# Will this change to a Trainium2 kernel pass its check?

The kernel runs 3 model parts in a row (llama1b, internvit, internlm) on the 8 cores of one Trainium2 chip. It is written with Tile and Bass and kept as a source tree under src/, which a build step joins into one file. The check builds it, runs it in the instruction-level simulator with the race detector on, and compares the outputs with a reference. The source before the change passes.

## The change

~~~diff
--- a/src/common/exchange.py
+++ b/src/common/exchange.py
@@ -39,7 +39,7 @@
                 g.sem_inc(sent.sem, 16)
         e.at[name, "got"], e.at[name, "sent"] = got.raise_by(ARRIVALS), sent.raise_by(16)
         own = e.gate("own_" + name, tensors)
-        e.act.wait(*after)
-        e.nc.scalar.dma_start(out=out[0], in_=src).then_inc(own.sem, 16)
+        e.sp.wait(*after)
+        e.nc.sync.dma_start(out=out[0], in_=src).then_inc(own.sem, 16)
         e.at[name, "own"] = own.raise_by(16)
 
--- a/src/common/stream.py
+++ b/src/common/stream.py
@@ -14,9 +14,11 @@
             self.n += 1
             e.sp.wait(*marks)
             gate = e.gate(f"load{self.n}", [self.tensors[s]])
-            for out, src in parts(self.tensors[s]):
+            for i, (out, src) in enumerate(parts(self.tensors[s])):
+                if i and key == "w_q":
+                    gate = e.gate(f"load{self.n}b", [self.tensors[s]])
                 e.nc.sync.dma_start(out=out, in_=src).then_inc(gate.sem, 16)
-                self.mark[key] = gate.raise_by(16)
+                self.mark[key] = self.mark[key, i] = gate.raise_by(16)
             self.slot_of[key] = s
             self.touched.add(s)
     def tensor(self, key):
--- a/src/llama/front.py
+++ b/src/llama/front.py
@@ -34,9 +34,8 @@
     b = e.banks.next(pe)
     wq = view(e.stream.tensor("w_q"), [16, 256])
     wkv = view(e.stream.tensor("w_kv"), [2, 16, 64])
-    pe.wait(e.stream.mark["w_q"])
     for k in range(16):
-        pe.wait(e.at["xT", t, k // 8])
+        pe.wait(e.at["xT", t, k // 8], e.stream.mark["w_q", k // 8])
         nc.tensor.matmul(out=b.f[:, 0:256], lhsT=a.xT[:, t % 2, k, :], rhs=wq[:, k, :], start=k == 0, stop=k == 15)
     pe.wait(e.stream.mark["w_kv"])
     for k in range(16):
--- a/src/llama/plan.py
+++ b/src/llama/plan.py
@@ -14,7 +14,7 @@
     w = lambda name: ins["llama1b_w_" + name]
     out = [
         x_tile(ins, 0),
-        ("w_q", lambda s: [(view(s, [16, 256]), features(w("q")[:, :], 16))]),
+        ("w_q", lambda s: [(view(s, [16, 256])[:, 8 * i : 8 * i + 8], features(w("q")[:, :], 16)[:, 8 * i : 8 * i + 8]) for i in range(2)]),
         ("w_kv", lambda s: [(view(s, [16, 64], 1024 * i), features(w(c)[:, :], 16)) for i, c in enumerate("kv")]),
         *(x_tile(ins, t) for t in range(1, 6)),
         ("w_o", lambda s: [(view(s, [2, 2048]), blocks(w("o")[:, :]))]),
--- a/src/schedule.py
+++ b/src/schedule.py
@@ -30,7 +30,7 @@
 LAYER2 = """
     Q0 Q1 v0 S0 S1 D0 M0 D1 S2 T0 D2 M1 S3 T1 M2 D3 S4 D4 V0 M3 T2 V1 M4 T3 X0 X1 V2 W0 W1 X2 T4 V3 W2 V4 X3 X4 W3 W4 N0 R4 P0 N1 R5 P1
     U0 R6 G0 U1 Z0 Y2 Y3 Y0 y0 G1 z0 G2 Y1"""
-LAYER3 = "G3 G4 K0 K1 Z1 Z2"
+LAYER3 = "K0 K1 Z1 Z2"
 LAST = "J0 J1 O0 O1"
 def run(tc, ins, outs):
     e = Env(tc, ins, outs)
@@ -44,14 +44,14 @@
     with section(e, "internvit"):
         late(e, LAYER2)
         e.exchange.to_rank0("y0", y0, a.y0[0:112, :], [y0, a.y0], [e.at["y0_all"]])
+        late(e, "G3 G4")
     store(e, pid, 0, y0)
     with section(e, "internlm"):
         late(e, LAYER3)
         e.exchange.to_rank0("y1", y1, a.y1[0:112, :], [y1, a.y1], [e.at["y1", i] for i in range(3)])
-    store(e, pid, 1, y1)
-    with section(e, "last"):
         late(e, LAST)
         e.exchange.to_rank0("y2", y2, a.y2[16:32, :], [y2, a.y2], [e.at["y2", side, q] for side in range(2) for q in range(2)])
+    store(e, pid, 1, y1)
     nc.sync.dma_start(out=outs[2][:, :].rearrange("(c i) n -> c i n", i=16), in_=y2[0:6], cond=pid < 1)
 def late(e, order):
     a = e.arena
@@ -74,6 +74,7 @@
         if step == "W4":
             iv_attention.send(e, 3, 5)
             e.stream.release("w2_qkvo", e.at["part2", 4, "pe"], e.at["qkv2", 1])
+        if step == "P0":
             e.exchange.credit("part2 free", [a.h3Tb[:]], [e.at[o, "sent"] for o in ("o20", "o21", "o23")])
         if step == "R6":
             for j in range(0, 8, 2):
@@ -123,8 +124,9 @@
     e.at["hTB free"] = (e.pe.sem, e.pe.count)
     e.nc.scalar.preload_act_table_set("natural_log_exp_and_others")
 def store(e, pid, i, y):
-    for t in range(i, 6):
-        r = first_row(t)
-        dst = e.outs[i][128 * (t - i) : 128 * (t - i) + 128, :].rearrange("(c i) n -> c i n", i=16)
-        e.nc.sync.dma_start(out=dst, in_=y[:, r : r + 16, :], cond=pid < 1)
+    for lo, hi in ((i, 3), (3, 6)):
+        dst = e.outs[i][128 * (lo - i) : 128 * (hi - i), :].rearrange("(t c r) n -> c t r n", c=8, r=16)
+        r = first_row(lo)
+        src = y[:, r : r + 16 * (hi - lo), :].rearrange("c (t r) n -> c t r n", r=16)
+        e.nc.sync.dma_start(out=dst, in_=src, cond=pid < 1)
 
~~~

## Review

The diff reorders steps, moves exchange and store calls and merges a section in src/schedule.py. Which sections, releases, credits and stores surround the moved lines in that file, and what does the section call of the diff's hunk wrap?

~~~text
$ cat -n src/schedule.py | sed -n '1,80p'
1	from src.common import consts
2	from src.common.env import Env
3	from src.common.names import BF
4	from src.common.sections import section
5	from src.common.rows import first_row
6	from src.internlm import front as lm_front
7	from src.internlm import mlp as lm_mlp
8	from src.internlm import plan as lm_plan
9	from src.internvit import attention as iv_attention
10	from src.internvit import front as iv_front
11	from src.internvit import middle as iv_middle
12	from src.internvit import mlp as iv_mlp
13	from src.internvit import plan as iv_plan
14	from src.internvit import tail as iv_tail
15	from src.llama import attention, front, middle, mlp, plan, tail
16	STEPS = {"F": front.turn, "Q": front.project, "R": front.rotary, "H": front.heads, "S": attention.scores, "D": attention.maxima, "M": attention.max_rows,
17	         "T": attention.weights, "V": attention.values, "X": attention.mix_columns, "W": attention.output,
18	         "A": middle.residual, "E": middle.scale, "B": middle.spread}
19	ATTEND1 = """
20	    F0 Q0 F1 R0 F2 Q1 H0 F3 S0 R1 Q2 D0 H1 R2 Q3 M0 H2 F4 R3 S1 T0 D1 Q4 H3 M1 S2 T1 D2 V0 R4 M2 V1 X0 S3 D3 T2 X1 W0 V2 W1 X2 M3 W2
21	    H4 F5 S4 Q5 D4 R5 A0 T3 H5 M4 E0 S5 D5 T4 B0 V3 M5 V4 X3 T5 X4 W3 V5 W4 X5 W5"""
22	LATE = {
23	    "L": tail.left, "a": tail.sum_left, "n": iv_front.norm, "p": iv_front.spread, "R": tail.right, "Y": tail.sum_right,
24	    "Q": iv_front.project, "v": iv_front.value_rows, "S": iv_attention.scores, "D": iv_attention.maxima, "M": iv_attention.max_rows,
25	    "T": iv_attention.weights, "V": iv_attention.values, "X": iv_attention.mix_columns, "W": iv_attention.output,
26	    "N": iv_middle.norm, "P": iv_middle.spread, "U": iv_mlp.up, "G": iv_mlp.down, "Z": iv_tail.run,
27	    "y": lm_front.norm, "z": lm_front.spread, "K": lm_mlp.up, "J": lm_mlp.down, "O": lm_mlp.rows_out,
28	}
29	HAND_OVER = "L1 L2 L3 L4 a0 n0 L5 R0 p0 R1 a1 n1 R2 p1 R3"
30	LAYER2 = """
31	    Q0 Q1 v0 S0 S1 D0 M0 D1 S2 T0 D2 M1 S3 T1 M2 D3 S4 D4 V0 M3 T2 V1 M4 T3 X0 X1 V2 W0 W1 X2 T4 V3 W2 V4 X3 X4 W3 W4 N0 R4 P0 N1 R5 P1
32	    U0 R6 G0 U1 Z0 Y2 Y3 Y0 y0 G1 z0 G2 Y1"""
33	LAYER3 = "G3 G4 K0 K1 Z1 Z2"
34	LAST = "J0 J1 O0 O1"
35	def run(tc, ins, outs):
36	    e = Env(tc, ins, outs)
37	    nc, a = tc.nc, e.arena
38	    pid = nc.sync.partition_id()
39	    y0, y1, y2 = (nc.dram_tensor(n, s, BF) for n, s in (("y0_all", [8, 112, 2048]), ("y1_all", [8, 112, 1024]), ("y2_all", [8, 16, 2048])))
40	    with section(e, "llama"):
41	        llama_attention(e, pid)
42	        llama_mlp(e)
43	        late(e, HAND_OVER)
44	    with section(e, "internvit"):
45	        late(e, LAYER2)
46	        e.exchange.to_rank0("y0", y0, a.y0[0:112, :], [y0, a.y0], [e.at["y0_all"]])
47	    store(e, pid, 0, y0)
48	    with section(e, "internlm"):
49	        late(e, LAYER3)
50	        e.exchange.to_rank0("y1", y1, a.y1[0:112, :], [y1, a.y1], [e.at["y1", i] for i in range(3)])
51	    store(e, pid, 1, y1)
52	    with section(e, "last"):
53	        late(e, LAST)
54	        e.exchange.to_rank0("y2", y2, a.y2[16:32, :], [y2, a.y2], [e.at["y2", side, q] for side in range(2) for q in range(2)])
55	    nc.sync.dma_start(out=outs[2][:, :].rearrange("(c i) n -> c i n", i=16), in_=y2[0:6], cond=pid < 1)
56	def late(e, order):
57	    a = e.arena
58	    table = e.nc.scalar.preload_act_table_set
59	    sends = {"L2": lambda: tail.send_left(e, 0), "L5": lambda: tail.send_left(e, 1), "R1": lambda: tail.send_right(e, 0, 2),
60	             "R3": lambda: tail.send_right(e, 2, 4), "W0": lambda: iv_attention.send(e, 0, 1), "W2": lambda: iv_attention.send(e, 1, 3),
61	             "G0": lambda: iv_mlp.send(e, 0, 1), "G2": lambda: iv_mlp.send(e, 1, 3), "G4": lambda: iv_mlp.send(e, 3, 5)}
62	    tables = {"N1": "gelu_apprx_tanh_and_others", "U1": "natural_log_exp_and_others", "y0": "silu_and_others"}
63	    for step in order.split():
64	        i = int(step[1])
65	        LATE[step[0]](e, i)
66	        if step in sends:
67	            sends[step]()
68	        if step in tables:
69	            table(tables[step])
70	        if step in ("R4", "R5", "R6"):
71	            tail.send_right(e, i, i + 1)
72	        if step == "L2":
73	            iv_front.ones(e)
74	        if step == "W4":
75	            iv_attention.send(e, 3, 5)
76	            e.stream.release("w2_qkvo", e.at["part2", 4, "pe"], e.at["qkv2", 1])
77	            e.exchange.credit("part2 free", [a.h3Tb[:]], [e.at[o, "sent"] for o in ("o20", "o21", "o23")])
78	        if step == "R6":
79	            for j in range(0, 8, 2):
80	                e.stream.release(("w_down", j), e.at["down"], e.at["h31", "got"])
~~~

The read shows four sections in run, stores between them, and the part2 free credit in late at step W4, moved by the diff to P0. Line 4 of src/schedule.py imports section from src.common.sections, which the diff re-bounds. What does section do on entry and exit, and to which engines?

~~~text
$ cat -n src/common/sections.py | sed -n '1,60p'
1	from contextlib import contextmanager
2	from src.common.lanes import Gate
3	@contextmanager
4	def section(e, name):
5	    before = {lane.name: lane.count for lane in e.lanes}
6	    e.gates.clear()
7	    e.stream.touched.clear()
8	    e.arena.touched.clear()
9	    done = {}
10	    with e.tc.tile_critical(name=name, done=done):
11	        yield
12	        placed = [t[:] for t in e.arena.touched.values()]
13	        wide = [*placed, e.banks.tensor[:], *(e.stream.tensors[s][:] for s in sorted(e.stream.touched))]
14	        for lane in e.lanes:
15	            if lane.count > before[lane.name]:
16	                end = Gate(e.tc, f"{name}_{lane.name}", [] if lane is e.pool else wide)
17	                lane.wait((lane.sem, lane.count))
18	                lane.eng.sem_inc(end.sem, 1)
19	                done[end.raise_by(1)] = end.tensors
20	        for g in e.gates:
21	            if all(lane.seen.get(g.sem.num, 0) < g.count for lane in e.lanes):
22	                done[g.sem, g.count] = [t[:] for t in g.tensors]
~~~

Lines 10 to 22 show that a section is a tile_critical whose done dict takes, for each lane that advanced inside, a fresh end gate at 1 with the wide tensor list (an empty list for Pool), and the gates whose count no lane has waited for, with their tensors. The diff changes the own-copy lane in src/common/exchange.py. What do to_rank0 and credit there wait on, and on which engine?

~~~text
$ cat -n src/common/exchange.py | sed -n '1,60p'
1	from concourse.replica_groups import get_cc_xor_peer_info
2	from src.common.names import ALL
3	ARRIVALS = 3 * 16 + 4 * 8
4	class Exchange:
5	    def __init__(self, e):
6	        self.e, self.first = e, True
7	    def send(self, name, out, src, tensors, after, repeat=None, rearrange=None, **sizes):
8	        e = self.e
9	        got, sent = e.gate("got_" + name, tensors[:1]), e.gate("sent_" + name, tensors[1:])
10	        e.pool.wait(*after)
11	        extra = dict(bir_kernel_barrier=ALL) if self.first else {}
12	        self.first = False
13	        kind = dict(repeat=repeat) if repeat else dict(rearrange=rearrange)
14	        e.nc.gpsimd.remote_dma_broadcast_einops(out, src, remote_sem=got.sem, local_sem=sent.sem, sizes=sizes or None, **kind, **extra)
15	        e.at[name, "got"] = got.raise_by(16)
16	        e.at[name, "sent"] = sent.raise_by(e.nc.gpsimd.remote_dma_broadcast_local_sem_inc)
17	    def credit(self, name, buffers, after):
18	        e = self.e
19	        gate, sent = e.gate("credit_" + name, []), e.gate("said_" + name, [])
20	        e.pool.wait(*after)
21	        word = e.nc.gpsimd.remote_sem_update_broadcast(gate.sem, sent.sem, replica_group_size=8, release=buffers)
22	        e.at[name] = gate.raise_by(word.ins.remote_sem_inc())
23	        e.at[name, "sent"] = sent.raise_by(word.ins.local_sem_inc())
24	    def to_rank0(self, name, out, src, tensors, after):
25	        e, g = self.e, self.e.nc.gpsimd
26	        got, sent = e.gate("got_" + name, tensors[:1]), e.gate("sent_" + name, tensors[1:])
27	        e.pool.wait(*after)
28	        for arm in g.switch_core_id(n=512):
29	            rank = arm.logical % 8
30	            if rank:
31	                to = get_cc_xor_peer_info(arm.logical, rank, node_id_4=arm.node_id_4)
32	                engines = bin(to.peer_dma_mask).count("1")
33	                assert engines == (16 if rank < 4 else 8)
34	                g.remote_dma(out[rank], src, got.sem, sent.sem, pid=to.peer_pid, routing_id=to.peer_routing_id, dma_engine_mask=to.peer_dma_mask)
35	                g.sem_inc(got.sem, ARRIVALS)
36	                if engines < 16:
37	                    g.sem_inc(sent.sem, 16 - engines)
38	            else:
39	                g.sem_inc(sent.sem, 16)
40	        e.at[name, "got"], e.at[name, "sent"] = got.raise_by(ARRIVALS), sent.raise_by(16)
41	        own = e.gate("own_" + name, tensors)
42	        e.act.wait(*after)
43	        e.nc.scalar.dma_start(out=out[0], in_=src).then_inc(own.sem, 16)
44	        e.at[name, "own"] = own.raise_by(16)
~~~

Lines 17 to 23 show credit waiting on Pool and releasing the buffers it is given, h3Tb in the call at src/schedule.py line 77; lines 41 to 44 show the own copy on Activation, which the diff moves to the sync queue. Hazard: the credit delayed to P0 may say h3Tb is free after writes start. Where are h3Tb, part2 and the credit used?

~~~text
$ grep -rnE 'h3Tb|part2|o20|o21|o23|h31"|h30"|h33"|y0_all|credit\(| free"|\.y0\b|"y0"' src
src/llama/tail.py:16:    e.at["y0 clear"] = e.pool.mark(e.nc.gpsimd.memset(e.arena.y0[32:64, 0:1024], 0.0))
src/llama/tail.py:26:        b.free = e.at["y0", half, q] = dve.mark(nc.vector.tensor_tensor(out=a.y0[rw, cols], in0=b.f[rw, :], in1=a.x1[rw, cols], op=OP.add))
src/llama/tail.py:48:    b.free = e.at["y0_all"] = dve.mark(nc.vector.tensor_tensor(out=a.y0[0:n, out], in0=b.f[0:n, :], in1=a.x1[0:n, out], op=OP.add))
src/internvit/mlp.py:6:    hT, per = (a.h3Tb, 64) if i else (a.h3Ta, 16)
src/internvit/mlp.py:46:    after = [e.at["down2", hi - 1, q] for q in range(2)] + [e.at["h31", "got"] if lo else None]
src/internvit/front.py:9:    free = [e.at["columns", 1], e.at["y0", half, 1]]
src/internvit/front.py:10:    e.at["normed2", half] = norms.normed(e, a.y0, HALF[half], [e.at["y0", half, q] for q in range(2)], free)[1]
src/internvit/front.py:22:    pool.wait(e.at["hTB free"])
src/internvit/attention.py:62:    dve.wait(e.at["mixT2", u], e.at.get(("part2", u - 2, "pe")))
src/internvit/attention.py:70:        m = e.at["part2", u, "pe"] = pe.mark(nc.tensor.matmul(out=b.f[:], lhsT=a.mix2T[:, u % 2], rhs=wo[:, 512 * q : 512 * q + 512], start=True, stop=True))
src/internvit/attention.py:73:        b.free = e.at["part2", u, q] = lane.mark(copy(out=a.part2[:, u, 512 * q : 512 * q + 512], in_=b.f[:]))
src/internvit/attention.py:76:    after = [e.at["part2", hi - 1, q] for q in range(2)] + [e.at["h21", "got"]]
src/internvit/attention.py:77:    e.exchange.send(f"o2{lo}", a.recv2[:, lo:hi, :], a.part2[:, lo:hi, :], [a.recv2, a.part2], after, rearrange="R (S i) t n -> S (R i) t n", i=16)
src/internvit/middle.py:5:PIECES = ([(0, "o20")], [(0, "o20"), (1, "o21"), (2, "o21"), (3, "o23"), (4, "o23")])
src/internvit/middle.py:14:        base = [(a.ident[0:n, 0:n], a.y0[0:n, cols]), (a.ones[0:1, 0:n], a.brow[0:1, cols])]
src/internvit/middle.py:22:    dst, src = (a.h3Tb, a.hs3b) if i else (a.h3Ta, a.hs3a)
src/internvit/middle.py:26:    after = [last, e.at["part2 free"]] if i else [last]
src/schedule.py:39:    y0, y1, y2 = (nc.dram_tensor(n, s, BF) for n, s in (("y0_all", [8, 112, 2048]), ("y1_all", [8, 112, 1024]), ("y2_all", [8, 16, 2048])))
src/schedule.py:46:        e.exchange.to_rank0("y0", y0, a.y0[0:112, :], [y0, a.y0], [e.at["y0_all"]])
src/schedule.py:62:    tables = {"N1": "gelu_apprx_tanh_and_others", "U1": "natural_log_exp_and_others", "y0": "silu_and_others"}
src/schedule.py:76:            e.stream.release("w2_qkvo", e.at["part2", 4, "pe"], e.at["qkv2", 1])
src/schedule.py:77:            e.exchange.credit("part2 free", [a.h3Tb[:]], [e.at[o, "sent"] for o in ("o20", "o21", "o23")])
src/schedule.py:80:                e.stream.release(("w_down", j), e.at["down"], e.at["h31", "got"])
src/schedule.py:81:            e.exchange.credit("hid free", [a.h4T[:], a.recv4[:]], [e.at["down"]])
src/schedule.py:123:    e.at["hTB free"] = (e.pe.sem, e.pe.count)
src/internlm/mlp.py:57:        lane.wait(m, e.at["y0_all"])
src/internlm/front.py:30:    e.exchange.send("h4", a.h4T[:], a.hs4[:].rearrange("p k n -> p (k n)"), [a.h4T, a.hs4], [last, e.at["hid free"]], repeat="R p f -> S p R f")
src/common/arena.py:18:    "y0": (TOP + 10784, [128, 2048], BF),
src/common/arena.py:62:    "part2": (TOP + 36384, [128, 5, 1024], BF),
src/common/arena.py:66:    "h3Tb": (TOP + 36384, [128, 8, 512], BF),
src/common/exchange.py:17:    def credit(self, name, buffers, after):
~~~

The grep shows part2 and h3Tb at the same offset, TOP + 36384, in src/common/arena.py lines 62 and 66, with the credit awaited at src/internvit/middle.py line 26. Hazards: release against part2 reads; G3 and G4 moved against tiles that share memory. Which other offsets overlap, and how does touching an arena name work?

~~~text
$ cat -n src/common/arena.py | sed -n '10,89p'
10	    "gains": (TOP + 960, [128, 80], BF),
11	    "z": (TOP + 1312, [128, 2, 4, 65], BF),
12	    "small": (TOP + 2368, [128, 48], F32),
13	    "eps": (TOP + 2560, [128, 1], F32),
14	    "small2": (TOP + 112832, [128, 64], F32),
15	    "ones": (TOP + 113088, [128, 112], BF),
16	    "x1": (TOP + 2592, [128, 2048], F32),
17	    "own": (TOP + 10784, [128, 2048], BF),
18	    "y0": (TOP + 10784, [128, 2048], BF),
19	    "xn": (TOP + 14880, [128, 2048], BF),
20	    "junk": (TOP + 14880, [128, 2048], BF),
21	    "xn2": (TOP + 14880, [128, 1024], BF),
22	    "brow": (TOP + 16928, [33, 1024], BF),
23	    "hs": (TOP + 18976, [128, 2, 16, 48], BF),
24	    "vecrows": (TOP + 18976, [128, 128], BF),
25	    "hs2a": (TOP + 18976, [128, 8, 32], BF),
26	    "hs2b": (TOP + 19488, [128, 8, 48], BF),
27	    "hs3a": (TOP + 20256, [128, 8, 16], BF),
28	    "hs3b": (TOP + 20512, [128, 8, 64], BF),
29	    "hs4": (TOP + 21536, [128, 16, 16], BF),
30	    "hTA": (TOP + 22048, [128, 8, 768], BF),
31	    "silu": (TOP + 34336, [128, 2, 384], F32),
32	    "pT": (TOP + 37408, [128, 2, 6, 4, 128], BF),
33	    "part": (TOP + 49696, [128, 3, 2048], BF),
34	    "recvA": (TOP + 61984, [128, 3, 2048], BF),
35	    "recvB": (TOP + 74272, [128, 3, 2048], BF),
36	    "xT": (TOP + 86560, [128, 2, 16, 128], BF),
37	    "qT": (TOP + 94752, [128, 4, 768], BF),
38	    "kT": (TOP + 100896, [128, 768], BF),
39	    "v": (TOP + 102432, [128, 6, 65], BF),
40	    "qk": (TOP + 103232, [128, 2, 5, 64], F32),
41	    "rot_a": (TOP + 105792, [128, 5, 64], F32),
42	    "rot_b": (TOP + 107072, [128, 5, 64], F32),
43	    "turned": (TOP + 108352, [128, 2, 5, 64], BF),
44	    "trig": (TOP + 109632, [128, 3, 6, 32], BF),
45	    "mix": (TOP + 110784, [128, 2, 4, 64], BF),
46	    "mixT": (TOP + 111808, [128, 2, 2, 128], BF),
47	    "hTB": (TOP + 37408, [128, 8, 768], BF),
48	    "hid": (TOP + 49696, [128, 8, 768], BF),
49	    "partL": (TOP + 61984, [128, 5, 1024], BF),
50	    "recvL": (TOP + 72224, [128, 5, 1024], BF),
51	    "recvR": (TOP + 22048, [128, 7, 1024], BF),
52	    "flat": (TOP + 91680, [128, 1024], BF),
53	    "h2Ta": (TOP + 36384, [128, 8, 256], BF),
54	    "h2Tb": (TOP + 40480, [128, 8, 384], BF),
55	    "v2": (TOP + 46624, [128, 5, 2, 65], BF),
56	    "v2T": (TOP + 47936, [128, 640], BF),
57	    "mix2": (TOP + 47936, [128, 2, 128], BF),
58	    "mix2T": (TOP + 48448, [128, 2, 128], BF),
59	    "q2T": (TOP + 82464, [128, 2, 640], BF),
60	    "k2T": (TOP + 85024, [128, 2, 640], BF),
61	    "p2T": (TOP + 66080, [128, 2, 10, 128], BF),
62	    "part2": (TOP + 36384, [128, 5, 1024], BF),
63	    "recv2": (TOP + 72224, [128, 5, 1024], BF),
64	    "x1b": (TOP + 87584, [128, 1024], F32),
65	    "h3Ta": (TOP + 93728, [128, 8, 128], BF),
66	    "h3Tb": (TOP + 36384, [128, 8, 512], BF),
67	    "hid2": (TOP + 82464, [128, 4, 640], BF),
68	    "recvM": (TOP + 46624, [128, 1, 1024], BF),
69	    "partM": (TOP + 61984, [128, 5, 1024], BF),
70	    "y1": (TOP + 91680, [128, 1024], BF),
71	    "h4T": (TOP + 49696, [128, 8, 256], BF),
72	    "recv4": (TOP + 53792, [128, 2, 1024], BF),
73	    "part4": (TOP + 57888, [128, 2048], BF),
74	    "hid3T": (TOP + 22048, [128, 8, 96], BF),
75	    "silu3": (TOP + 23584, [128, 2, 384], F32),
76	    "y2": (TOP + 2592, [128, 2048], BF),
77	}
78	LATE = (TOP + 96448, TOP + 104640)
79	END = max(at + (4 if dt is F32 else 2) * prod(shape[1:]) for at, shape, dt in PLAN.values())
80	class Arena:
81	    def __init__(self, nc):
82	        start = -(-nc.sbuf_base // 32) * 32
83	        place = lambda name, at, shape, dt: nc.alloc_sbuf_tensor_at(name, shape, dt, offset=start + at)
84	        self.slots = [place(f"slot{i}", at, [128, SLOT // 2], BF) for i, at in enumerate([*range(0, TOP, SLOT), *LATE])]
85	        self.places, self.touched = {name: place(name, *row) for name, row in PLAN.items()}, {}
86	    def __getattr__(self, name):
87	        tensor = self.touched[name] = self.places[name]
88	        return tensor
~~~

Lines 62 and 66 put part2 (5 x 1024 BF) and h3Tb (8 x 512 BF) on the same start, and lines 86 to 88 show that a name is touched when it is read. Middle.py lines 22 and 26 were printed as the h3Tb sender. How does its spread order Pool sends with the credit once P0 precedes it?

~~~text
$ cat -n src/internvit/middle.py | sed -n '1,40p'
1	from src.common import rows
2	from src.common.names import AF
3	from src.internvit import norms
4	ROWS = (slice(0, 32), slice(0, 112))
5	PIECES = ([(0, "o20")], [(0, "o20"), (1, "o21"), (2, "o21"), (3, "o23"), (4, "o23")])
6	def norm(e, i):
7	    nc, a, act = e.nc, e.arena, e.act
8	    rw = ROWS[i]
9	    n, ready = rw.stop, []
10	    e.pe.wait(e.at["fold", 0])
11	    for q in range(2):
12	        cols = slice(512 * q, 512 * q + 512)
13	        b = e.banks.next(e.pe)
14	        base = [(a.ident[0:n, 0:n], a.y0[0:n, cols]), (a.ones[0:1, 0:n], a.brow[0:1, cols])]
15	        act.wait(rows.gather(e, b, [(u + 1, a.recv2[:, u, cols], e.at[name, "got"]) for u, name in PIECES[i]], base))
16	        b.free = act.mark(nc.scalar.activation(out=a.x1b[rw, cols], in_=b.f[rw, :], func=AF.Copy))
17	        ready.append(b.free)
18	    e.at["x1b", i] = b.free
19	    e.at["normed3", i] = norms.normed(e, a.x1b, rw, ready, [e.at["turned2", 1], e.at.get(("turned3", i - 1))])
20	def spread(e, i):
21	    a = e.arena
22	    dst, src = (a.h3Tb, a.hs3b) if i else (a.h3Ta, a.hs3a)
23	    takes = [(32, 48, src[:, :, 0:16]), (64, 112, src[:, :, 16:64])] if i else [(16, 32, src[:])]
24	    last = norms.turned(e, ROWS[i], e.at["normed3", i], "internvit_g_m", "internvit_b_m", takes)
25	    e.at["turned3", i] = (e.pe.sem, e.pe.count)
26	    after = [last, e.at["part2 free"]] if i else [last]
27	    e.exchange.send(f"h3{i}", dst[:], src[:].rearrange("p k n -> p (k n)"), [dst, src], after, repeat="R p f -> S p R f")
~~~

Lines 24 to 27 leave h31 waiting for part2 free after P0, so the credit precedes its reader in LAYER2. Open: moving G3 and G4 inside internvit removes a section entry before their writes, and partM shares TOP + 61984 with partL. Who reads and writes partL, partM, p2T, flat, y1, y2, x1, recvM and silu3?

~~~text
$ grep -rnE 'a\.(partL|partM|p2T|flat|y1|y2|x1|recvM|recvR|silu3|hid3T|part4|recv4|hid2)\b|"sent"|first_row|HALF =|def gate|getattr\(' src
src/llama/tail.py:8:        e.at["left", t, q] = mlp.down(e, t, q, a.partL[:, t - 1, 512 * q : 512 * q + 512])
src/llama/tail.py:12:    e.exchange.send(f"l{half}", a.recvL[:, lo:hi, :], a.partL[:, lo:hi, :], [a.recvL, a.partL], [e.at["left", hi, q] for q in range(2)], rearrange="R (S i) t n -> S (R i) t n", i=16)
src/llama/tail.py:26:        b.free = e.at["y0", half, q] = dve.mark(nc.vector.tensor_tensor(out=a.y0[rw, cols], in0=b.f[rw, :], in1=a.x1[rw, cols], op=OP.add))
src/llama/tail.py:32:        e.at["right", i, q] = mlp.down(e, t, 2 * side + q, a.partL[:, slot, 512 * q : 512 * q + 512], [e.at[sent, "sent"]])
src/llama/tail.py:37:    e.exchange.send(f"r{lo}", a.recvR[:, lo:hi, :], a.partL[:, s : s + hi - lo, :], [a.recvR, a.partL], after, rearrange="R (S i) t n -> S (R i) t n", i=16)
src/llama/tail.py:43:    pieces = [(0, a.recvR[:, 0, cols], got(0))] if q < 2 else [(t, a.recvR[:, t + 1, cols], got(t + 1)) for t in range(6)]
src/llama/tail.py:48:    b.free = e.at["y0_all"] = dve.mark(nc.vector.tensor_tensor(out=a.y0[0:n, out], in0=b.f[0:n, :], in1=a.x1[0:n, out], op=OP.add))
src/llama/mlp.py:23:    dve.wait(mu, bg.free, *(e.at[f"o{t}", "sent"] for t in (3, 4, 5)))
src/llama/attention.py:90:        lane.wait(m, e.at.get((f"o{t - 3}", "sent")))
src/llama/middle.py:11:    e.at["x1_zero"] = e.pool.mark(nc.gpsimd.memset(a.x1[32:64, :], 0.0))
src/llama/middle.py:15:        r = rows.first_row(t)
src/llama/middle.py:29:        b.free = dve.mark(nc.vector.tensor_tensor(out=a.x1[rw, cols], in0=b.f[rw, :], in1=a.own[rw, cols], op=OP.add))
src/llama/middle.py:31:        squared = act.mark(nc.scalar.activation(out=a.junk[rw, cols], in_=a.x1[rw, cols], func=AF.Square, accum_out=sq[:, q : q + 1]))
src/llama/middle.py:48:    e.at["left1", half] = act.mark(nc.scalar.activation(out=a.xn[rw, 0:1024], in_=a.x1[rw, 0:1024], func=AF.Copy, scale=rs))
src/llama/middle.py:49:    e.at["right1", half] = dve.mark(nc.vector.tensor_scalar(out=a.xn[rw, 1024:2048], in0=a.x1[rw, 1024:2048], scalar1=rs, scalar2=None, op0=OP.mult))
src/internvit/tail.py:12:        recv = a.recv2 if i else a.recvM
src/internvit/tail.py:14:        b.free = e.at["y1", i] = dve.mark(nc.vector.tensor_tensor(out=a.y1[rw, cols], in0=b.f[rw, :], in1=a.x1b[rw, cols], op=OP.add))
src/internvit/mlp.py:22:                dst = a.hid2[:, jj, 128 * i : 128 * i + 8 * per].rearrange("p (u r i) -> p r u i", r=8, i=16)
src/internvit/mlp.py:30:    part = a.partM[:, (4, 0, 1, 2, 3)[u], :]
src/internvit/mlp.py:31:    free = [e.at["values2", 4]] if u == 0 else [e.at["r5", "sent"], e.at["r6", "sent"]]
src/internvit/mlp.py:35:            ins = nc.tensor.matmul(out=b.f[:], lhsT=a.hid2[:, j, 128 * u : 128 * u + 128], rhs=w[:, j, 512 * q : 512 * q + 512], start=j == 0, stop=j == 3)
src/internvit/mlp.py:45:    recv, at = (a.recv2, lo) if lo else (a.recvM, 0)
src/internvit/mlp.py:47:    e.exchange.send(f"m{lo}", recv[:, at : at + hi - lo, :], a.partM[:, s : s + hi - lo, :], [recv, a.partM], after, rearrange="R (S i) t n -> S (R i) t n", i=16)
src/internvit/front.py:5:HALF = (slice(0, 48), slice(64, 112))
src/internvit/plan.py:13:    gate = e.gate(ls, [a.flat, a.brow])
src/internvit/plan.py:16:    nc.sync.dma_start(out=a.flat[:], in_=e.ins["internvit_" + ls][:].unsqueeze(0).broadcast_to([128, 1024])).then_inc(gate.sem, 16)
src/internvit/plan.py:23:    pool.wait(pool.mark(nc.gpsimd.tensor_tensor(out=w, in0=w, in1=a.flat[:].unsqueeze(1).broadcast_to([128, n, 1024]), op=OP.mult)))
src/internvit/plan.py:24:    e.at["fold", i] = pool.mark(nc.gpsimd.tensor_tensor(out=row, in0=row, in1=a.flat[32 * i : 32 * i + 1, :], op=OP.mult))
src/internvit/attention.py:35:    act.wait(e.at.get(("values2", u - 2)), e.at["r2", "sent"])
src/internvit/attention.py:43:        b.free = e.at["exp2", u] = act.mark(nc.scalar.activation(out=a.p2T[:, u % 2, b0 : b0 + n], in_=b.f[:, 0 : 128 * n].rearrange("p (b n) -> p b n", n=128), func=AF.Exp, scale=0.125))
src/internvit/attention.py:50:            ins = nc.tensor.matmul(out=b.f[:, 65 * h : 65 * h + 65], lhsT=a.p2T[:, u % 2, 5 * h + r, :], rhs=a.v2[:, r, h, :], start=r == 0, stop=r == 4)
src/schedule.py:5:from src.common.rows import first_row
src/schedule.py:50:        e.exchange.to_rank0("y1", y1, a.y1[0:112, :], [y1, a.y1], [e.at["y1", i] for i in range(3)])
src/schedule.py:54:        e.exchange.to_rank0("y2", y2, a.y2[16:32, :], [y2, a.y2], [e.at["y2", side, q] for side in range(2) for q in range(2)])
src/schedule.py:77:            e.exchange.credit("part2 free", [a.h3Tb[:]], [e.at[o, "sent"] for o in ("o20", "o21", "o23")])
src/schedule.py:81:            e.exchange.credit("hid free", [a.h4T[:], a.recv4[:]], [e.at["down"]])
src/schedule.py:127:        r = first_row(t)
src/internlm/mlp.py:24:    bg.free = act.mark(nc.scalar.activation(out=a.silu3[:, half], in_=bg.f[:, 0:384], func=AF.Silu))
src/internlm/mlp.py:26:    bu.free = e.at["hid3", half] = dve.mark(nc.vector.tensor_tensor(out=a.hid3T[:, 4 * half : 4 * half + 4, :], in0=bu.f[:, 0:384].rearrange("p (j n) -> p j n", j=4), in1=a.silu3[:, half].rearrange("p (j n) -> p j n", j=4), op=OP.mult))
src/internlm/mlp.py:30:    e.at["part4"] = e.pool.mark(e.nc.gpsimd.memset(e.arena.part4[96:128, :], 0.0))
(60 lines in all)
~~~

The grep shows src/internvit/mlp.py lines 30 and 31: partM pieces 2 and 3 serve u 3 and 4, and free names r5 and r6 sends, not r4. src/llama/tail.py line 32 writes partL by slot. Which slots do R4, R5 and R6 use and does a send of another name read pieces 2 and 3?

~~~text
$ cat -n src/llama/tail.py | sed -n '1,50p'
1	from src.common import rows
2	from src.common.names import OP
3	from src.llama import mlp
4	PIECE_SLOT = (0, 1, 2, 3, 0, 0, 1)
5	def left(e, t):
6	    a = e.arena
7	    for q in range(2):
8	        e.at["left", t, q] = mlp.down(e, t, q, a.partL[:, t - 1, 512 * q : 512 * q + 512])
9	def send_left(e, half):
10	    a = e.arena
11	    lo, hi = ((0, 2), (2, 5))[half]
12	    e.exchange.send(f"l{half}", a.recvL[:, lo:hi, :], a.partL[:, lo:hi, :], [a.recvL, a.partL], [e.at["left", hi, q] for q in range(2)], rearrange="R (S i) t n -> S (R i) t n", i=16)
13	def clear(e):
14	    e.pool.wait(e.at["columns", 1])
15	    e.pool.settle()
16	    e.at["y0 clear"] = e.pool.mark(e.nc.gpsimd.memset(e.arena.y0[32:64, 0:1024], 0.0))
17	    e.pool.wait(e.at["y0 clear"])
18	def sum_left(e, half):
19	    nc, a, dve = e.nc, e.arena, e.dve
20	    dve.wait(e.at["y0 clear"])
21	    rw = slice(64 * half, 64 * half + 48)
22	    for q in range(2):
23	        cols = slice(512 * q, 512 * q + 512)
24	        b = e.banks.next(e.pe)
25	        dve.wait(rows.gather(e, b, [(t, a.recvL[:, t - 1, cols], e.at[f"l{half}", "got"]) for t in ((1, 2), (3, 4, 5))[half]]))
26	        b.free = e.at["y0", half, q] = dve.mark(nc.vector.tensor_tensor(out=a.y0[rw, cols], in0=b.f[rw, :], in1=a.x1[rw, cols], op=OP.add))
27	def right(e, i):
28	    a = e.arena
29	    t, side, slot = max(i - 1, 0), min(i, 1), PIECE_SLOT[i]
30	    sent = {0: "l0", 1: "l0", 2: "l1", 3: "l1", 4: "r0", 5: "r4", 6: "r0"}[i]
31	    for q in range(2):
32	        e.at["right", i, q] = mlp.down(e, t, 2 * side + q, a.partL[:, slot, 512 * q : 512 * q + 512], [e.at[sent, "sent"]])
33	def send_right(e, lo, hi):
34	    a = e.arena
35	    s = PIECE_SLOT[lo]
36	    after = [e.at["right", hi - 1, q] for q in range(2)] + [e.at["l1", "got"]]
37	    e.exchange.send(f"r{lo}", a.recvR[:, lo:hi, :], a.partL[:, s : s + hi - lo, :], [a.recvR, a.partL], after, rearrange="R (S i) t n -> S (R i) t n", i=16)
38	def sum_right(e, q):
39	    nc, a, dve = e.nc, e.arena, e.dve
40	    cols = slice(512 * (q % 2), 512 * (q % 2) + 512)
41	    got = lambda i: e.at[{0: "r0", 1: "r0", 2: "r2", 3: "r2", 4: "r4", 5: "r5", 6: "r6"}[i], "got"]
42	    b = e.banks.next(e.pe)
43	    pieces = [(0, a.recvR[:, 0, cols], got(0))] if q < 2 else [(t, a.recvR[:, t + 1, cols], got(t + 1)) for t in range(6)]
44	    dve.wait(rows.gather(e, b, pieces))
45	    n = 16 if q < 2 else 112
46	    out = slice(512 * q, 512 * q + 512)
47	    dve.wait(e.at["normed2", 0], e.at["normed2", 1])
48	    b.free = e.at["y0_all"] = dve.mark(nc.vector.tensor_tensor(out=a.y0[0:n, out], in0=b.f[0:n, :], in1=a.x1[0:n, out], op=OP.add))
~~~

Tail.py line 4 puts r4 and r5 in slot 0, r6 in slot 1, r2 in slots 2 and 3; attention.py line 35 waits r2 sent on act. That closes partM pieces 2 and 3. Open: K and J after the merged boundary. Which waits guard y2, part4, hid3T and silu3 in src/internlm/mlp.py?

~~~text
$ cat -n src/internlm/mlp.py | sed -n '1,64p'
1	from src.common import rows
2	from src.common.names import AF, OP
3	from src.llama.plan import view
4	def up(e, half):
5	    nc, a, pe, act, dve = e.nc, e.arena, e.pe, e.act, e.dve
6	    pe.wait(e.at["h4", "got"])
7	    banks = []
8	    for c in ("gate", "up"):
9	        b = e.banks.next(pe)
10	        for j in range(4):
11	            for k in range(16):
12	                key = ("w3", c, k // 4)
13	                if j == 0:
14	                    pe.wait(e.stream.mark[key])
15	                w = view(e.stream.tensor(key), [4, 1024])[:, k % 4, 512 * half + 128 * j : 512 * half + 128 * j + 128]
16	                ins = nc.tensor.matmul(out=b.f[:, 96 * j : 96 * j + 96], lhsT=w, rhs=a.h4T[:, 0:6, 16 * k : 16 * k + 16], start=k == 0, stop=k == 15)
17	        banks.append((b, pe.mark(ins)))
18	    if half:
19	        for c in ("gate", "up"):
20	            for s in range(4):
21	                e.stream.release(("w3", c, s), banks[1][1])
22	    (bg, mg), (bu, mu) = banks
23	    act.wait(mg)
24	    bg.free = act.mark(nc.scalar.activation(out=a.silu3[:, half], in_=bg.f[:, 0:384], func=AF.Silu))
25	    dve.wait(mu, bg.free)
26	    bu.free = e.at["hid3", half] = dve.mark(nc.vector.tensor_tensor(out=a.hid3T[:, 4 * half : 4 * half + 4, :], in0=bu.f[:, 0:384].rearrange("p (j n) -> p j n", j=4), in1=a.silu3[:, half].rearrange("p (j n) -> p j n", j=4), op=OP.mult))
27	def clear(e):
28	    e.pool.wait(e.at["down"])
29	    e.pool.settle()
30	    e.at["part4"] = e.pool.mark(e.nc.gpsimd.memset(e.arena.part4[96:128, :], 0.0))
31	    e.pool.wait(e.at["part4"])
32	def down(e, side):
33	    nc, a, pe = e.nc, e.arena, e.pe
34	    pe.wait(e.at["hid3", 0], e.at["hid3", 1])
35	    marks = []
36	    for q in (2 * side, 2 * side + 1):
37	        b = e.banks.next(pe)
38	        for j in range(8):
39	            key = ("w3", "down", j // 2)
40	            pe.wait(e.stream.mark[key])
41	            w = view(e.stream.tensor(key), [2, 2048])[:, j % 2, 512 * q : 512 * q + 512]
42	            ins = nc.tensor.matmul(out=b.f[0:96, :], lhsT=a.hid3T[:, j, :], rhs=w, start=j == 0, stop=j == 7)
43	        m = pe.mark(ins)
44	        lane, copy = ((e.act, nc.scalar.copy), (e.dve, nc.vector.tensor_copy))[q % 2]
45	        lane.wait(m, e.at["part4"])
46	        b.free = lane.mark(copy(out=a.part4[0:96, 512 * q : 512 * q + 512], in_=b.f[0:96, :]))
47	        marks.append(b.free)
48	    cols = slice(1024 * side, 1024 * side + 1024)
49	    e.exchange.send(f"d4{side}", a.recv4[:, side, :], a.part4[:, cols], [a.recv4, a.part4], marks, rearrange="R (S i) n -> S (R i) n", i=16)
50	def rows_out(e, side):
51	    nc, a = e.nc, e.arena
52	    for q in range(2):
53	        cols = slice(512 * q, 512 * q + 512)
54	        b = e.banks.next(e.pe)
55	        m = rows.gather(e, b, [(1, a.recv4[:, side, cols], e.at[f"d4{side}", "got"])], [(a.ident[0:32, 0:32], a.y1[0:32, cols])])
56	        lane, copy = ((e.act, nc.scalar.copy), (e.dve, nc.vector.tensor_copy))[q]
57	        lane.wait(m, e.at["y0_all"])
58	        b.free = e.at["y2", side, q] = lane.mark(copy(out=a.y2[0:32, 1024 * side + 512 * q : 1024 * side + 512 * q + 512], in_=b.f[0:32, :]))
~~~

Line 57 guards y2 by y0_all and line 45 part4 by its own mark; lines 25 and 34 guard the reads of silu3 and hid3T by lane marks; but rows_out line 55 has PE read y1 rows 0 to 32 with no y1 mark, formerly behind a section entry. In src/common/rows.py, does gather wait before the base matmul, and what rows does first_row give?

~~~text
$ cat -n src/common/rows.py | sed -n '1,40p'
1	from src.common.names import AF, AXIS, OP
2	def first_row(t):
3	    return 64 * (t // 3) + 16 * (t % 3)
4	def gather(e, bank, pieces, base=()):
5	    nc, a, last = e.nc, e.arena, len(base) + len(pieces) - 1
6	    for i, (lhsT, rhs) in enumerate(base):
7	        nc.tensor.matmul(out=bank.f[0 : lhsT.shape[1], :], lhsT=lhsT, rhs=rhs, start=i == 0, stop=i == last)
8	    n = base[0][0].shape[1] if base else 112
9	    for i, (t, src, *marks) in enumerate(pieces, len(base)):
10	        e.pe.wait(*marks)
11	        r = first_row(t)
12	        ins = nc.tensor.matmul(out=bank.f[0:n, :], lhsT=a.pick[:, 96 - r : 96 - r + n], rhs=src, start=i == 0, stop=i == last)
13	    return e.pe.mark(ins)
14	def columns(e, src, rows, blocks, ready, evacuate):
15	    nc, a, pe = e.nc, e.arena, e.pe
16	    n = rows.stop - rows.start
17	    block = src[:, 0 : 128 * blocks].rearrange("p (f k) -> p k f", k=blocks)
18	    pe.wait(*ready)
19	    for k0 in range(0, blocks, 8):
20	        b = e.banks.next(pe)
21	        for k in range(8):
22	            ins = nc.tensor.transpose(out=b.b[:, 128 * k : 128 * k + n], in_=block[rows, k0 + k, :], identity=a.ident[rows, rows])
23	        b.free = evacuate(b, k0, pe.mark(ins))
24	    return b.free
~~~

Lines 6 to 10 show that gather issues base matmuls before waiting on its pieces, so O0's first read of y1 gets no wait from d40; first_row gives contiguous rows 0 to 48 and 64 to 112, so store addresses agree. Which y1 rows do Z0, Z1 and Z2 write in src/internvit/tail.py?

~~~text
$ cat -n src/internvit/tail.py | sed -n '1,30p'
1	from src.common import rows
2	from src.common.names import OP
3	def run(e, i):
4	    nc, a, pe, dve = e.nc, e.arena, e.pe, e.dve
5	    rw, pieces = ((slice(0, 32), [(0, "m0")]), (slice(32, 64), [(1, "m1")]), (slice(64, 112), [(2, "m1"), (3, "m3"), (4, "m3")]))[i]
6	    n = rw.stop
7	    pe.wait(e.at["fold", 1])
8	    for q in range(2):
9	        cols = slice(512 * q, 512 * q + 512)
10	        b = e.banks.next(pe)
11	        base = [(a.ones[32:33, 0:n], a.brow[32:33, cols])]
12	        recv = a.recv2 if i else a.recvM
13	        dve.wait(rows.gather(e, b, [(u + 1, recv[:, u, cols], e.at[name, "got"]) for u, name in pieces], base), e.at["x1b", 1])
14	        b.free = e.at["y1", i] = dve.mark(nc.vector.tensor_tensor(out=a.y1[rw, cols], in0=b.f[rw, :], in1=a.x1b[rw, cols], op=OP.add))
~~~

Lines 5 and 14 show Z0 writing y1 rows 0 to 32 on the vector lane; Z0 stays in internvit, so O0's read still lies behind the internlm entry. Open: SP waits, the second w_q gate and semaphore reuse. In src/common/lanes.py, how do Gate, wait and seen work?

~~~text
$ cat -n src/common/lanes.py | sed -n '1,75p'
1	class Lane:
2	    def __init__(self, tc, eng, name):
3	        self.eng, self.name, self.sem, self.count, self.seen = eng, name, tc.alloc_semaphore(name), 0, {}
4	    def mark(self, ins):
5	        ins.then_inc(self.sem, 1)
6	        self.count += 1
7	        return self.sem, self.count
8	    def settle(self):
9	        self.wait((self.sem, self.count))
10	    def wait(self, *marks):
11	        for m in marks:
12	            if m is not None and self.seen.get(m[0].num, 0) < m[1]:
13	                self.eng.wait_ge(*m)
14	                self.seen[m[0].num] = m[1]
15	class Gate:
16	    def __init__(self, tc, name, tensors):
17	        self.sem, self.count, self.tensors = tc.alloc_semaphore(name), 0, tensors
18	    def raise_by(self, n):
19	        self.count += n
20	        return self.sem, self.count
~~~

In src/common/lanes.py lines 1 to 20, each Gate allocates its own semaphore, wait is a per-lane threshold cached in seen, so the w_q halves and SP waits are separate. Slot keys in stream.py, bank rotation and the simulator's view of two switch_core_id blocks in one section were not read and stay open. Does the changed kernel pass the check?

## Verdict

1. The diff changes sections, the part2 credit, own-copy queue, w_q load and stores.
2. G3 and G4 lose a section entry. Their partM pieces 2 and 3 were r2's slots (tail.py:4); attention.py:35 waits r2 sent on act before the exp2 writes, which PE reads in turn, and mlp.py:31 waits r5 and r6. G4's send still waits h31 got (mlp.py:46). Closed.
3. The credit moves from W4 to P0. LAYER2 has P0 before P1, and middle.py:26 waits the credit only for i=1, so h3Tb over part2 (arena.py:62, 66) stays guarded; P0's own send does not need it, so no cycle appears.
4. The merged last section: rows_out reads y1 rows 0 to 32 before any wait in gather (rows.py:6-10), the weightiest risk. Those rows come from Z0 (internvit/tail.py:5), which stays in internvit, so the read lies behind the internlm entry; Z1 and Z2 write other rows. y2 lies over x1 and waits y0_all (mlp.py:57). Closed.
5. Own copies wait the same marks on SP (exchange.py:42). Each Gate has its own semaphore (lanes.py:17), so w_q halves cannot mix, and PE waits for each half.
6. first_row (rows.py:3) makes the merged store rows contiguous.
7. Open, weighed as unlikely to fail: slot keys in stream.py, bank rotation, two switch_core_id blocks in one section.

Forecast: passes.

## The check

~~~text
tile_stack_llama1b_internvit_internlm.py: 30 modules, 1263 lines
Relative error of output 0 in the simulator: 4.035e-03
Relative error of output 1 in the simulator: 5.367e-03
Relative error of output 2 in the simulator: 6.604e-03
1 passed
~~~

## What the pass rests on

The check passed with relative errors of 4.035e-03, 5.367e-03 and 6.604e-03, and gave no sign of a failure from bank rotation, slot keys or two switch_core_id blocks. The wait for the second w_q half is new to the diff. In src/llama/front.py, what else does project wait on before reading the last 8 blocks?

~~~text
$ cat -n src/llama/front.py | sed -n '1,58p'
1	from src.common.consts import gain
2	from src.common.norm import inv_sqrt
3	from src.common.names import AF, F32, OP
4	from src.llama.plan import view
5	def trig(e, t):
6	    a = e.arena
7	    gate = e.gate(f"trig{t}", [a.trig])
8	    for i, name in enumerate(("cos", "sin")):
9	        e.nc.scalar.dma_start(out=a.trig[:, i, t], in_=e.ins["llama1b_" + name][128 * t : 128 * t + 128, :]).then_inc(gate.sem, 16)
10	        e.at["trig", t] = gate.raise_by(16)
11	def turn(e, t):
12	    nc, a, pe, act, dve = e.nc, e.arena, e.pe, e.act, e.dve
13	    key = ("x", t)
14	    x = e.stream.tensor(key)[:, 0:2048]
15	    block, loaded = x.rearrange("p (f k) -> p k f", k=16), e.stream.mark[key]
16	    g = gain(e, "llama1b_g_a")
17	    for h in range(2):
18	        b = e.banks.next(pe)
19	        pe.wait(loaded, e.at["ident"])
20	        for k in range(8):
21	            ins = nc.tensor.transpose(out=b.b[:, 128 * k : 128 * k + 128], in_=block[:, 8 * h + k, :], identity=a.ident[:])
22	        turned = pe.mark(ins)
23	        dve.wait(turned, e.at["llama1b_g_a"], e.at.get(("qkv", t - 2)))
24	        b.free = e.at["xT", t, h] = dve.mark(nc.vector.tensor_tensor(
25	            out=a.xT[:, t % 2, 8 * h : 8 * h + 8, :], in0=b.b[:].rearrange("p (k n) -> p k n", n=128),
26	            in1=g[:, 8 * h : 8 * h + 8].unsqueeze(2).broadcast_to([128, 8, 128]), op=OP.mult))
27	    act.wait(loaded)
28	    ss, rs = a.small[:, t : t + 1], a.small[:, 8 + t : 9 + t]
29	    squared = act.mark(nc.scalar.activation(out=a.junk[:], in_=x, func=AF.Square, accum_out=ss))
30	    e.stream.release(key, turned, squared)
31	    e.at["rs", t] = inv_sqrt(e, rs, ss, 1.0 / 2048, squared)
32	def project(e, t):
33	    nc, a, pe, act = e.nc, e.arena, e.pe, e.act
34	    b = e.banks.next(pe)
35	    wq = view(e.stream.tensor("w_q"), [16, 256])
36	    wkv = view(e.stream.tensor("w_kv"), [2, 16, 64])
37	    for k in range(16):
38	        pe.wait(e.at["xT", t, k // 8], e.stream.mark["w_q", k // 8])
39	        nc.tensor.matmul(out=b.f[:, 0:256], lhsT=a.xT[:, t % 2, k, :], rhs=wq[:, k, :], start=k == 0, stop=k == 15)
40	    pe.wait(e.stream.mark["w_kv"])
41	    for k in range(16):
42	        ins = nc.tensor.matmul(out=b.f[:, 256:384], lhsT=a.xT[:, t % 2, k, :], rhs=wkv[:, :, k, :], start=k == 0, stop=k == 15)
43	    e.at["qkv", t] = pe.mark(ins)
44	    if t == 5:
45	        e.stream.release("w_q", e.at["qkv", t])
46	        e.stream.release("w_kv", e.at["qkv", t])
47	    act.wait(e.at["qkv", t], e.at["rs", t], e.at.get(("turned", t - 2)))
48	    rs = a.small[:, 8 + t : 9 + t]
49	    e.at["qk", t] = act.mark(nc.scalar.activation(out=a.qk[:, t % 2], in_=b.f[:, 0:320], func=AF.Copy, scale=rs))
50	    b.free = e.at["v", t] = act.mark(nc.scalar.activation(out=a.v[:, t, 0:64], in_=b.f[:, 320:384], func=AF.Copy, scale=rs))
51	def rotary(e, t):
52	    nc, a, dve, pool = e.nc, e.arena, e.dve, e.pool
53	    qk, ra, rb = a.qk[:, t % 2], a.rot_a, a.rot_b
54	    cos, sin = (a.trig[:, i, t, :] for i in range(2))
55	    pool.wait(e.at["qk", t], e.at["trig", t], e.at.get(("turned", t - 1)))
56	    nc.gpsimd.tensor_tensor(out=rb[:, :, 0:32], in0=qk[:, :, 32:64], in1=sin.unsqueeze(1).broadcast_to([128, 5, 32]), op=OP.mult)
57	    e.at["crossed", t] = pool.mark(nc.gpsimd.tensor_tensor(out=rb[:, :, 32:64], in0=qk[:, :, 0:32], in1=sin.unsqueeze(1).broadcast_to([128, 5, 32]), op=OP.mult))
58	    dve.wait(e.at["qk", t], e.at["trig", t], e.at.get(("turned", t - 1)))
~~~

The passing run left open how src/common/stream.py, changed by the diff, places and gates the two w_q halves. Which gate does each half raise, what does SP wait on before it issues them, and does tensor add any wait for a reader of the slot?

~~~text
$ cat -n src/common/stream.py | sed -n '1,40p'
1	class Stream:
2	    def __init__(self, e, tensors, now):
3	        self.e, self.tensors = e, tensors
4	        self.queue, self.free, self.slot_of, self.mark, self.n = [], [(s, ()) for s in range(now)], {}, {}, 0
5	        self.touched = set()
6	    def want(self, *loads):
7	        self.queue += loads
8	        self.feed()
9	    def feed(self):
10	        e = self.e
11	        while self.queue and self.free:
12	            key, parts = self.queue.pop(0)
13	            s, marks = self.free.pop(0)
14	            self.n += 1
15	            e.sp.wait(*marks)
16	            gate = e.gate(f"load{self.n}", [self.tensors[s]])
17	            for i, (out, src) in enumerate(parts(self.tensors[s])):
18	                if i and key == "w_q":
19	                    gate = e.gate(f"load{self.n}b", [self.tensors[s]])
20	                e.nc.sync.dma_start(out=out, in_=src).then_inc(gate.sem, 16)
21	                self.mark[key] = self.mark[key, i] = gate.raise_by(16)
22	            self.slot_of[key] = s
23	            self.touched.add(s)
24	    def tensor(self, key):
25	        self.touched.add(self.slot_of[key])
26	        return self.tensors[self.slot_of[key]]
27	    def release(self, key, *marks):
28	        self.free.append((self.slot_of[key], marks))
29	        self.feed()
30	    def join(self, slot, *marks):
31	        self.free.append((slot, marks))
32	        self.feed()
~~~

Front.py line 38 holds the wait on the second gate; stream.py lines 15 to 21 add a gate for half 1 only for w_q, and tensor adds no wait. Without half 1's wait, a missing order may surface as RaceCondition or as an uninitialized read. Which of the two checks does the library text put first?

~~~text
$ grep -rnE 'RaceCondition|uninitialized' lib/concourse
(library or docs, not printed)
~~~

The grep does not show which check comes first. Do lines 95 to 170 of lib/concourse/race_detector.pyi say whether a race or an uninitialized read is reported first?

~~~text
$ cat -n lib/concourse/race_detector.pyi | sed -n '95,170p'
(library or docs, not printed)
~~~

Lines 95 to 170 of race_detector.pyi do not say whether a race or an uninitialized read is reported first. The patch makes src/llama/front.py line 38 wait for half 0 alone. Does the check then fail, and under the race detector's own name or the read check's?

The wait on mark w_q, 1 at front.py line 38 guards PE's matmuls k 8 to 15 against the second w_q DMA, which raises its own gate (stream.py lines 18 to 21). Half 0's gate says nothing of that DMA; xT comes from the x load, and w_kv is awaited at line 40, after these matmuls. Without the wait, the first project reads blocks 8 to 15 of the slot while the load may be in flight: a data race, or an uninitialized read if the bytes are still unwritten.

~~~diff
--- a/src/llama/front.py
+++ b/src/llama/front.py
@@ -35,7 +35,7 @@
     wq = view(e.stream.tensor("w_q"), [16, 256])
     wkv = view(e.stream.tensor("w_kv"), [2, 16, 64])
     for k in range(16):
-        pe.wait(e.at["xT", t, k // 8], e.stream.mark["w_q", k // 8])
+        pe.wait(e.at["xT", t, k // 8], e.stream.mark["w_q", 0])
         nc.tensor.matmul(out=b.f[:, 0:256], lhsT=a.xT[:, t % 2, k, :], rhs=wq[:, k, :], start=k == 0, stop=k == 15)
     pe.wait(e.stream.mark["w_kv"])
     for k in range(16):
~~~

The build likely succeeds and the run stops with a RaceCondition data race on the w_q slot, between the second w_q DMA on the sync queue and a PE matmul of the first project step.

~~~text
tile_stack_llama1b_internvit_internlm.py: 30 modules, 1263 lines
E   concourse.bass_interp.WorkerRaceCondition: Worker process crashed during simulation: 1 (exit code 1), 2 (exit code 1), 3 (exit code 1), 4 (exit code 1), 5 (exit code 1), 6 (exit code 1), 7 (exit code 1), 8 (exit code 1)
E   Worker 1 raised bass_rust.RaceCondition: Single-core race (core 0)
E   READ(timed_kernel/slot1_95) without proper synchronization with prior op WRITE(timed_kernel/slot1_95) that updates load2b to 16, but this READ only waited on load2b >= 0. The prior op is SDMA packets on HWDGE queue of SP (qSPDynamicHW) engines 0,1,2,3,4,5,6,7,8,9,10,11,12,13,14,15 (#2 on engine 0).
E   Prior Instruction I-185 :  SP DMACopy out=[dt.bfloat16@timed_kernel/slot1_95_set+2048:[[4096, 128], [1, 2048]]] in=[dt.bfloat16@llama1b_w_q_set+2048:[[4096, 128], [1, 2048]]] queue=qSPDynamicHW mode=Copy oob_is_err=True cce_op=AluOpType.bypass single_packet=False ant_dge_precooked=True  update:S[load2b]+=16 layer=timed_kernel
E   Current Instruction I-280 :  PE Matmult wait:S[dve]>=4 out=[dt.float32@banks_set+1024:[[4096, 128], [1, 256]]] in=[dt.bfloat16@timed_kernel/slot1_95_set+2048:[[4096, 128], [1, 256]], dt.bfloat16@timed_kernel/xT_138_set+1024:[[4096, 128], [1, 128]]] start_tensor_calc=False stop_tensor_calc=False tile_size=(128, 128) tile_position=(0, 0)  layer=timed_kernel
E   Prior WRITE AP: PhysicalAccessPattern(ap=[[4096, 128], [1, 2048]], offset=2048, dtype=dt.bfloat16, dynamic_ap_info=None, memref='timed_kernel/slot1_95', memsetref='timed_kernel/slot1_95_set', shape_register=None, bass_ap=None)
E   Current READ AP: PhysicalAccessPattern(ap=[[4096, 128], [1, 256]], offset=2048, dtype=dt.bfloat16, dynamic_ap_info=None, memref='timed_kernel/slot1_95', memsetref='timed_kernel/slot1_95_set', shape_register=None, bass_ap=None)
E   Shadow view of prior WRITE:15
E   Shadow view of current READ:99
E   Prior Instruction Traceback:
E     File "test_sim_stack_llama1b_internvit_internlm.py", line 1161, in test_tile_stack_llama1b_internvit_internlm
E       _rtest()
E     File "test_sim_stack_llama1b_internvit_internlm.py", line 867, in test_tile_stack_llama1b_internvit_internlm
E       _ret = tile_stack_llama1b_internvit_internlm_kernel(tc, ins, outs)
E     File "src/main.py:6, in tile_stack_llama1b_internvit_internlm_kernel
E       schedule__run(tc, ins, outs)
E     File "src/schedule.py:41, in schedule__run
E       schedule__llama_attention(e, pid)
E     File "src/schedule.py:86, in schedule__llama_attention
E       e.stream.want(*loads[:13])
E     File "src/common/stream.py:8, in want
E       self.feed()
E     File "src/common/stream.py:20, in feed
E       e.nc.sync.dma_start(out=out, in_=src).then_inc(gate.sem, 16)
E   Current Instruction Traceback:
E     File "test_sim_stack_llama1b_internvit_internlm.py", line 1161, in test_tile_stack_llama1b_internvit_internlm
E       _rtest()
E     File "test_sim_stack_llama1b_internvit_internlm.py", line 867, in test_tile_stack_llama1b_internvit_internlm
E       _ret = tile_stack_llama1b_internvit_internlm_kernel(tc, ins, outs)
E     File "src/main.py:6, in tile_stack_llama1b_internvit_internlm_kernel
E       schedule__run(tc, ins, outs)
E     File "src/schedule.py:41, in schedule__run
E       schedule__llama_attention(e, pid)
E     File "src/schedule.py:94, in schedule__llama_attention
E       schedule__STEPS[step[0]](e, int(step[1]))
E     File "src/llama/front.py:39, in llama_front__project
E       nc.tensor.matmul(out=b.f[:, 0:256], lhsT=a.xT[:, t % 2, k, :], rhs=wq[:, k, :], start=k == 0, stop=k == 15)
E   caused by RuntimeError: in instruction I-280: OpDebugInfo(OpDebugInfoData { op_name: None, tensorizer_id: None, filename: Some("tile_stack_llama1b_internvit_internlm.py"), lineno: Some(934), bass_funcname: Some("llama_front__project"), kernel_name: Some("test_tile_stack_llama1b_internvit_internlm:timed_kernel"), 
E   (The other workers' errors are in this exception's `raised`, and on stderr.)
1 failed
~~~

## Why

In the changed kernel, src/common/stream.py gives the second w_q DMA on the SP queue its own gate (load2b in the race message), and src/llama/front.py line 38 makes PE wait for it before blocks 8 to 15; that version passed. With half 0's mark awaited there instead, the run ended in a RaceCondition: the Matmult of line 39 read slot1 with load2b waited for only to 0, against the SP DMACopy that raises load2b to 16. The runs isolate this wait alone; the moved G3 and G4, the later credit, the merged section, the own copies on SP and the joined stores were not tested singly. In these runs, w_q held where PE's reads followed a wait on the gate raised by the DMA loading those blocks, and raced where that wait was missing.

Read before the verdict: src/schedule.py:1-80, src/common/sections.py:1-60, src/common/exchange.py:1-60, src/common/arena.py:10-89, src/internvit/middle.py:1-40, src/llama/tail.py:1-50, src/internlm/mlp.py:1-64, src/common/rows.py:1-40, src/internvit/tail.py:1-30, src/common/lanes.py:1-75.
